# Will this change to a Trainium2 kernel pass its check?

The kernel runs 3 model parts in a row (pe, gru, lumina) on the 8 cores of one Trainium2 chip. It is written with Tile and Bass and kept as a source tree under src/, which a build step joins into one file. The check builds it, runs it in the instruction-level simulator with the race detector on, and compares the outputs with a reference. The source before the change passes.

## The change

~~~diff
--- a/src/common/sems.py
+++ b/src/common/sems.py
@@ -34,8 +34,8 @@
                     bank.append(Sem(tc, f"{engine}_{i}"))
                 assert not hasattr(self, name), name
                 setattr(self, name, bank[i].rebase())
-def close(nc, a, s, done, engines, early=(), dram=(), most=None, late=()):
-    named = [n for _, names in early for n in names]
+def close(nc, a, s, done, engines, early=(), dram=(), most=None, late=(), but=()):
+    named = [n for _, names in early for n in names] + list(but)
     for sem, names in early:
         done[(sem.sem, sem.n)] = a.whole(*names)
     if most:
--- a/src/lumina/mlp.py
+++ b/src/lumina/mlp.py
@@ -8,10 +8,11 @@
 def wires(tc):
     left = tc.alloc_semaphore("hid_left")
     return [Wire(tc, f"hid{m}", left) for m in CHUNKS]
-def hidden(nc, a, t, s, stream, tk, k):
+def hidden(nc, a, t, s, stream, tk, rows, k):
     if k == 0:
         for ticket in tk["lw_gu"]:
             stream.need(nc.tensor, ticket)
+        rows.need(nc.tensor)
     m, u = k // 2, k % 2
     s.sg.wait(nc.tensor, k - 1)
     s.hd.wait(nc.tensor, k - 1)
--- a/src/lumina/proj.py
+++ b/src/lumina/proj.py
@@ -5,9 +5,10 @@
     for odd in range(2):
         last = nc.vector.tensor_copy(t["lrb"][64 * odd : 64 * odd + 64, :, :], t["lrecv"][64:128, odd::2, 1, :])
     s.rb.up(last)
-def project(nc, a, t, s, stream, tk):
+def project(nc, a, t, s, stream, tk, heads):
     for ticket in tk["lw_o"]:
         stream.need(nc.tensor, ticket)
+    heads.need(nc.tensor)
     for i in range(12):
         if i == 8:
             s.rb.wait(nc.tensor, 1)
@@ -30,7 +31,7 @@
 def deal(nc, a, t, s):
     s.pr.wait(nc.tensor, 1)
     s.xm.wait(nc.tensor, 1)
-    s.px.up(nc.tensor.matmul(a.bank(7, c.W), lhsT=t["lperm"][:, :], rhs=t["lxm"][:, :], start=True, stop=True))
+    s.px.up(nc.tensor.matmul(a.bank(3, c.W), lhsT=t["lperm"][:, :], rhs=t["lxm"][:, :], start=True, stop=True))
     s.px.wait(nc.scalar, 1)
-    s.xs.up(nc.scalar.copy(t["lxs"][:, :], a.bank(7, c.W)))
+    s.xs.up(nc.scalar.copy(t["lxs"][:, :], a.bank(3, c.W)))
 
--- a/src/lumina/sections.py
+++ b/src/lumina/sections.py
@@ -48,28 +48,24 @@
             qkv.store_values(nc, a, t, s, u)
         attention.divide(nc, a, t, s)
         close(nc, a, s, done, "dve act pe", [(s.sd, ["lsend"])], [every])
-def early_rows(tc, a, t, k, stream, tk):
+def arrive(tc, wire):
+    s = Sems(tc, f"arrive_{wire.name}", own="fin")
+    done = {}
+    with tc.tile_critical(name=f"arrive_{wire.name}", done=done):
+        wire.need(tc.nc.sync)
+        s.fin.up(tc.nc.sync.drain(fusable=True))
+        done[(s.fin.sem, s.fin.n)] = []
+def project(tc, a, t, k, ins, stream, tk, heads, rows, x):
     nc = tc.nc
-    s = Sems(tc, "le", own="yp fin", pe="pe")
-    done = {}
-    a.used.clear()
-    with tc.tile_critical(name="gru_early_rows", done=done):
-        gru_out.early(nc, a, t, k, s, stream, tk)
-        gru_out.store_early(nc, a, t, s)
-        s.pe.wait(nc.sync, 1)
-        close(nc, a, s, done, "act pe", [(s.yp, ["gyp"])])
-def project(tc, a, t, k, ins, stream, tk, heads):
-    nc = tc.nc
-    s = Sems(tc, "lo", own="ho xs fin", pe="pj fm mp px", act="rl rp mr", dve="rb m4 xt xm st fi fo hs hr m1 pr")
+    s = Sems(tc, "lo", own="ho xs yp fin", pe="pj fm mp px pe", act="rl rp mr", dve="rb m4 xt xm st fi fo hs hr m1 pr")
     done = {}
     a.used.clear()
     with tc.tile_critical(name="lumina_projection", done=done):
-        tk["lw_down"] = [load.mlp_down(nc, t, ins, stream, 0)]
-        heads.need(nc.vector, nc.tensor)
+        heads.need(nc.vector)
         proj.pair_up(nc, t, s)
         s.m1.up(nc.vector.memset(t["lone"][:, :], 1.0))
         proj.permutation(nc, t, k, s)
-        proj.project(nc, a, t, s, stream, tk)
+        proj.project(nc, a, t, s, stream, tk, heads)
         proj.add(nc, a, t, s, stream, tk)
         ln.stats(nc, t, s, t["lxm"][:, :])
         ln.mix(nc, a, t, k, s, 2)
@@ -79,18 +75,26 @@
         ln.turn(nc, s, t["lh2_own"][:, :, :], t["lh2"][:, :])
         proj.deal(nc, a, t, s)
         mod.spread_own(nc, a, t, s)
-        warm(nc, a, t, 14, 5)
-        close(nc, a, s, done, "dve pe act", [(s.ho, ["lh2_own"]), (s.xs, ["lxs"])])
+        s.ho.wait(nc.gpsimd, 1)
+        rows.put(nc, t["lh2_all"][:, :, :, :], t["lh2_own"][:, :, :], repeat="R p q i -> S p R q i")
+        s.xs.wait(nc.gpsimd, 1)
+        x.put(nc, t["lx_all"][:, :], t["lxs"][:, :], rearrange="R (S i) f -> S (R i) f")
+        gru_out.early(nc, a, t, k, s, stream, tk)
+        gru_out.store_early(nc, a, t, s)
+        warm(nc, a, t, 6, 5)
+        for wire, names in ((rows, ["lh2_own", "lh2_all"]), (x, ["lxs", "lx_all"])):
+            done[(wire.left, wire.n)] = a.whole(*names)
+        close(nc, a, s, done, "dve pe act", [(s.yp, ["gyp"])], but=["lh2_own", "lh2_all", "lxs", "lx_all"])
 def last(tc, a, t, k, ins, stream, tk, rows, chunks, x):
     nc = tc.nc
     s = Sems(tc, "lm", own="hd y0 y1 fin", pe="pg pd", act="sg", dve="yt")
     done = {}
     a.used.clear()
     with tc.tile_critical(name="lumina_mlp", done=done):
-        rows.need(nc.tensor, nc.sync)
-        tk["lw_down"].append(load.mlp_down(nc, t, ins, stream, 1))
+        rows.need(nc.sync)
+        tk["lw_down"] = [load.mlp_down(nc, t, ins, stream, half) for half in range(2)]
         for i in mlp.STEPS:
-            mlp.hidden(nc, a, t, s, stream, tk, i)
+            mlp.hidden(nc, a, t, s, stream, tk, rows, i)
             mlp.silu(nc, a, t, s, i)
             mlp.multiply(nc, a, t, s, i)
         for m in mlp.CHUNKS:
--- a/src/schedule.py
+++ b/src/schedule.py
@@ -64,14 +64,11 @@
         tc.no_sync_barrier()
         heads.send(tc, (t["lrecv"][:, :, :, :], t["lsend"][:, :, :, :]), rearrange="R p S n i -> S p R n i")
         tc.no_sync_barrier()
-        sections.early_rows(tc, a, t, k, stream, tk)
+        sections.arrive(tc, heads)
         for buf in (y0_g, y0_e):
             pe_out.store(nc, buf, outs[0], pid == 0)
         tc.no_sync_barrier()
-        sections.project(tc, a, t, k, ins, stream, tk, heads)
-        tc.no_sync_barrier()
-        rows2.send(tc, (t["lh2_all"][:, :, :, :], t["lh2_own"][:, :, :]), repeat="R p q i -> S p R q i")
-        x.send(tc, (t["lx_all"][:, :], t["lxs"][:, :]), rearrange="R (S i) f -> S (R i) f")
+        sections.project(tc, a, t, k, ins, stream, tk, heads, rows2, x)
         tc.no_sync_barrier()
         first.send(2, gru_out.sends(t, y1), [y1[:, :]])
     tc.no_sync_barrier()
~~~

## Review

The diff moves the early GRU rows into the section lumina_projection and issues the rows and x sends inside it through put. This look opens src/lumina/sections.py around those hunks: which sections surround it, and which semaphores and tiles does the old early_rows use?

~~~text
$ cat -n src/lumina/sections.py | sed -n '1,80p'
1	from src.common.sems import Sems, close
2	from src.common.warm import warm
3	from src.gru import out as gru_out
4	from src.lumina import attention, ln, load, mlp, mod, proj, qkv
5	def attend(tc, a, t, k, ins, stream, tk, every, rows):
6	    nc = tc.nc
7	    s = Sems(tc, "la", own="sd fin", pe="pj pv ms st2 po mp", act="q0 lr rs ex ln rc mr", dve="h2 on vs sq qg tt ro gr")
8	    done = {}
9	    a.used.clear()
10	    with tc.tile_critical(name="lumina_attention", done=done):
11	        tk |= load.rows(nc, t, every, stream)
12	        tk["lw_o"] += [load.w_o_rest(nc, t, ins, stream, 0)] + load.w_o(nc, t, ins, stream, range(2, 8))
13	        rows.need(nc.tensor)
14	        for j in range(3):
15	            qkv.project(nc, a, t, s, j)
16	        qkv.means_and_turns(nc, a, t, k, s, (0, 1))
17	        qkv.values(nc, a, t, s, 0)
18	        qkv.means_and_turns(nc, a, t, k, s, (2,))
19	        qkv.values(nc, a, t, s, 1)
20	        for h in range(3):
21	            attention.scores(nc, a, t, s, h)
22	        warm(nc, a, t, 4)
23	        for h in range(3):
24	            attention.weigh(nc, a, t, s, h)
25	        s.gr.wait(nc.tensor, 1)
26	        for i in range(3):
27	            mod.spread_rows(nc, a, t, s, stream, tk, i)
28	        for j in range(3):
29	            qkv.add_bias(nc, a, t, s, j)
30	        qkv.root(nc, a, t, k, s, (0, 1))
31	        qkv.root(nc, a, t, k, s, (2,))
32	        for i in range(2):
33	            attention.exponentials(nc, a, t, s, i)
34	        attention.invert(nc, a, t, s)
35	        for i in range(3):
36	            mod.store_rows(nc, a, t, s, i)
37	        s.gr.up(nc.vector.tensor_copy(t["lgroup"][:, :].rearrange("k (g m) -> k g m", g=4), k.ident32[0:4, 0:4].unsqueeze(2).broadcast_to([4, 4, 32])))
38	        s.on.up(nc.vector.memset(t["lV"][:, :, :], 1.0))
39	        nc.vector.memset(t["lsend"][0:64, :, 1, :], 0.0)
40	        s.on.wait(nc.vector, 1)
41	        rows.need(nc.vector)
42	        qkv.spread(nc, t, s)
43	        for j in range(3):
44	            qkv.scale_square(nc, t, s, j)
45	        qkv.turn(nc, a, t, s, (0, 1))
46	        qkv.turn(nc, a, t, s, (2,))
47	        for u in range(2):
48	            qkv.store_values(nc, a, t, s, u)
49	        attention.divide(nc, a, t, s)
50	        close(nc, a, s, done, "dve act pe", [(s.sd, ["lsend"])], [every])
51	def early_rows(tc, a, t, k, stream, tk):
52	    nc = tc.nc
53	    s = Sems(tc, "le", own="yp fin", pe="pe")
54	    done = {}
55	    a.used.clear()
56	    with tc.tile_critical(name="gru_early_rows", done=done):
57	        gru_out.early(nc, a, t, k, s, stream, tk)
58	        gru_out.store_early(nc, a, t, s)
59	        s.pe.wait(nc.sync, 1)
60	        close(nc, a, s, done, "act pe", [(s.yp, ["gyp"])])
61	def project(tc, a, t, k, ins, stream, tk, heads):
62	    nc = tc.nc
63	    s = Sems(tc, "lo", own="ho xs fin", pe="pj fm mp px", act="rl rp mr", dve="rb m4 xt xm st fi fo hs hr m1 pr")
64	    done = {}
65	    a.used.clear()
66	    with tc.tile_critical(name="lumina_projection", done=done):
67	        tk["lw_down"] = [load.mlp_down(nc, t, ins, stream, 0)]
68	        heads.need(nc.vector, nc.tensor)
69	        proj.pair_up(nc, t, s)
70	        s.m1.up(nc.vector.memset(t["lone"][:, :], 1.0))
71	        proj.permutation(nc, t, k, s)
72	        proj.project(nc, a, t, s, stream, tk)
73	        proj.add(nc, a, t, s, stream, tk)
74	        ln.stats(nc, t, s, t["lxm"][:, :])
75	        ln.mix(nc, a, t, k, s, 2)
76	        ln.unmix(nc, a, t, s, 2)
77	        ln.rstd(nc, t, k, s)
78	        ln.normalize_second(nc, t, s)
79	        ln.turn(nc, s, t["lh2_own"][:, :, :], t["lh2"][:, :])
80	        proj.deal(nc, a, t, s)
~~~

The lines show that early_rows used its own Sems le with yp, fin and pe, and that its close call names the engines act and pe and pairs yp with gyp. The diff now runs gru_out.early after proj.deal on a.bank(3). This look, from the early and store_early calls, asks: which banks, operands and semaphores do those functions of src/gru/out.py use?

~~~text
$ cat -n src/gru/out.py | sed -n '1,60p'
1	from concourse import mybir
2	from src.common.arena import BF
3	from src.gru import config as c
4	ALU = mybir.AluOpType
5	HALVES = ((0, 512), (512, 256))
6	def half(a, n):
7	    return a.bank(7, HALVES[n][1], rows=slice(64 * n, 64 * n + 64))
8	def early(nc, a, t, k, s, stream, tk):
9	    pe = nc.tensor
10	    for ticket in tk["gb_o"]:
11	        stream.need(pe, ticket)
12	    for n, (at, w) in enumerate(HALVES):
13	        pe.matmul(half(a, n), lhsT=k.ident[0:64, 0:64], rhs=t["y_g"][0:64, at : at + w], start=True, stop=False, skip_group_check=True)
14	        pe.matmul(half(a, n), lhsT=t["ones"][0:1, 0:64], rhs=t["gb_o"][:, at : at + w], start=False, stop=False, skip_group_check=True)
15	    for q in range(c.K):
16	        for n, (at, w) in enumerate(HALVES):
17	            last = pe.matmul(half(a, n), lhsT=t["gst"][:, q, 0:64], rhs=t["gw_o"][:, q, at : at + w], start=False, stop=q == c.K - 1, skip_group_check=True)
18	    s.pe.up(last)
19	def store_early(nc, a, t, s):
20	    s.pe.wait(nc.scalar, 1)
21	    for n, (at, w) in enumerate(HALVES):
22	        s.yp.up(nc.scalar.copy(t["gyp"][:, at : at + w], half(a, n)))
23	def last(nc, a, t, s, stream, tk):
24	    for ticket in tk["gw_o"]:
25	        stream.need(nc.tensor, ticket)
26	    s.r.wait(nc.tensor, c.STEPS)
27	    for q in range(c.K):
28	        s.hm.wait(nc.tensor, 2 * c.STEPS + 1 + q // 3)
29	        for g in range(c.FOLD):
30	            last = nc.tensor.matmul(a.bank(0, c.W, rows=slice(32 * g, 32 * g + 32)), lhsT=t["gst"][:, q, 64:96], rhs=t["gw_o"][:, q, c.W * g : c.W * g + c.W], start=q == 0, stop=q == c.K - 1, skip_group_check=True)
31	    s.pl.up(last)
32	def unfold(nc, a, t, s):
33	    s.yl.wait(nc.tensor, 1)
34	    for half in range(2):
35	        last = nc.tensor.matmul(a.bank(3, c.W, at=c.W * half), lhsT=t["gpick"][:, half, :], rhs=t["gy4"][:, :], start=True, stop=True, skip_group_check=True)
36	    s.pu.up(last)
37	def picks(nc, t, k, s):
38	    for half in range(2):
39	        pick = k.ident.rearrange("p (j b i) -> p j b i", j=2, b=2)[:, :, half, :]
40	        s.se.up(nc.vector.tensor_copy(t["gpick"][:, half, :].rearrange("p (d j i) -> p d j i", d=2, j=2), pick.unsqueeze(1).broadcast_to([128, 2, 2, 32])))
41	def store_unfolded(nc, a, t, s):
42	    s.pu.wait(nc.scalar, 1)
43	    s.yu.up(nc.scalar.copy(t["gyl"][:, :], a.bank(3, 2 * c.W)))
44	def residual(nc, t, s, stream, tk):
45	    v = nc.vector
46	    for ticket in tk["gb4"] + tk["gx4"]:
47	        stream.need(v, ticket)
48	    s.rs.up(v.tensor_tensor(out=t["gx4"][:, :], in0=t["gx4"][:, :], in1=t["gb4"][:, :], op=ALU.add))
49	def add_last(nc, a, t, s):
50	    s.pl.wait(nc.vector, 1)
51	    s.rs.wait(nc.vector, 1)
52	    s.yl.up(nc.vector.tensor_tensor(out=t["gy4"][:, :], in0=a.bank(0, c.W), in1=t["gx4"][:, :], op=ALU.add))
53	def buffer(nc):
54	    return nc.dram_tensor("y1_all", [c.STEPS * 128, c.D], BF)
55	def sends(t, buf):
56	    rows = buf[:, :].rearrange("(t r i) f -> r t i f", t=c.STEPS, r=8)
57	    out = [(lambda rank: rows[rank, 0:4], t["gyp"][:, :])]
58	    for g in range(2):
59	        cols = slice(2 * c.W * g, 2 * c.W * g + 2 * c.W)
60	        out.append((lambda rank, cols=cols: rows[rank, 4:6, :, cols], t["gyl"][32 * g : 32 * g + 32, :]))
~~~

early writes bank 7 through half at lines 7 and 13 to 17, so it shares bank 7 with whoever uses it in lumina_projection; line 18 raises pe and line 20 waits for it on scalar. This look, from the proj hunk in the diff, asks which banks project, add, permutation and deal use in src/lumina/proj.py.

~~~text
$ cat -n src/lumina/proj.py | sed -n '1,37p'
1	from concourse import mybir
2	from src.lumina import config as c
3	ALU = mybir.AluOpType
4	def pair_up(nc, t, s):
5	    for odd in range(2):
6	        last = nc.vector.tensor_copy(t["lrb"][64 * odd : 64 * odd + 64, :, :], t["lrecv"][64:128, odd::2, 1, :])
7	    s.rb.up(last)
8	def project(nc, a, t, s, stream, tk):
9	    for ticket in tk["lw_o"]:
10	        stream.need(nc.tensor, ticket)
11	    for i in range(12):
12	        if i == 8:
13	            s.rb.wait(nc.tensor, 1)
14	        left = t["lrecv"][:, i, 0, :] if i < 8 else t["lrb"][:, i - 8, :]
15	        w = t[("lw_o0", "lw_o1", "lw_ob")[i // 4]][:, i % 4, :]
16	        for g in range(4):
17	            last = nc.tensor.matmul(a.bank(0, c.W, rows=slice(32 * g, 32 * g + 32)), lhsT=left, rhs=w[:, c.W * g : c.W * g + c.W], start=i == 0, stop=i == 11, skip_group_check=True)
18	    s.pj.up(last)
19	def add(nc, a, t, s, stream, tk):
20	    v = nc.vector
21	    s.m4.up(v.tensor_scalar(t["mod4"][:, :], t["mod4"][:, :], 1.0, None, ALU.add))
22	    s.pj.wait(v, 1)
23	    s.xt.up(v.tensor_tensor(out=t["lt32"][:, :], in0=a.bank(0, c.W), in1=t["mod2"][:, :], op=ALU.mult))
24	    s.xt.wait(v, 1)
25	    s.xm.up(v.tensor_tensor(out=t["lxm"][:, :], in0=t["gyl"][:, :], in1=t["lt32"][:, :], op=ALU.add))
26	    s.xm.wait(v, 1)
27	def permutation(nc, t, k, s):
28	    cut = lambda x, pattern: x.rearrange(pattern, g=4, t=2)
29	    s.pr.up(nc.vector.tensor_copy(cut(t["lperm"][:, :], "p (t g i) -> p t g i"), cut(k.ident32[:, :], "p (g t i) -> p t g i")))
30	def deal(nc, a, t, s):
31	    s.pr.wait(nc.tensor, 1)
32	    s.xm.wait(nc.tensor, 1)
33	    s.px.up(nc.tensor.matmul(a.bank(7, c.W), lhsT=t["lperm"][:, :], rhs=t["lxm"][:, :], start=True, stop=True))
34	    s.px.wait(nc.scalar, 1)
35	    s.xs.up(nc.scalar.copy(t["lxs"][:, :], a.bank(7, c.W)))
~~~

project and add use bank 0; deal used bank 7 and now bank 3, copied by scalar at line 35. This look, from the a.bank calls in the diff, searches src/ for bank calls to see: which bank do ln.mix, ln.unmix, mod.spread_own and warm use, and do they take 3 or 7?

~~~text
$ grep -rnE 'bank\(|warm\(|def bank|def whole|close\(' src
src/pe/proj.py:6:    return a.bank(n, rows=slice(0, 96)) if own == "g" else a.bank(2)
src/pe/proj.py:16:        s.ls.up(nc.tensor.matmul(a.bank(4 + n), lhsT=t["ones"][0:1, :], rhs=t["ls_a"][:, 512 * n : 512 * n + 512], start=True, stop=True))
src/pe/proj.py:18:        s.la.up(nc.scalar.copy(t["ls_all"][:, 512 * n : 512 * n + 512], a.bank(4 + n)))
src/pe/proj.py:33:                pe.matmul(a.bank(2, rows=slice(64 * f, 64 * f + 64)), lhsT=t["ones"][0:1, 0:64], rhs=t["lb_o"][:, 512 * f : 512 * f + 512], start=False, stop=False, skip_group_check=True)
src/pe/proj.py:42:                last = nc.tensor.matmul(a.bank(2, rows=slice(64 * f, 64 * f + 64)), lhsT=t["recv"][:, ch, c.G :], rhs=t["w_o"][:, ch, 512 * f : 512 * f + 512], start=False, stop=ch == 7, skip_group_check=True)
src/pe/mlp.py:15:    ps = a.bank(UP_BANKS[m % 4], 160)
src/pe/mlp.py:21:    s.ge.up(nc.scalar.activation(t["hid"][:, m, :], a.bank(UP_BANKS[m % 4], 160), AF.Gelu_apprx_tanh, bias=t["vec"][:, 16 + m : 17 + m]))
src/pe/mlp.py:32:    return a.bank(2 + i % 2, 96, at=96 * (i // 2))
src/pe/mlp.py:51:        last = nc.tensor.matmul(a.bank(6, rows=slice(64 * n, 64 * n + 64)), lhsT=t["hid"][:, i, 96:160], rhs=t["w_down"][:, i, 512 * n : 512 * n + 512], start=i == 0, stop=False, skip_group_check=True)
src/pe/mlp.py:58:            last = nc.tensor.matmul(a.bank(bank, rows=slice(64 * n, 64 * n + 64)), lhsT=t["ones"][0:1, 0:64], rhs=t[x][:, 512 * n : 512 * n + 512], start=bank == 5, stop=True, skip_group_check=True)
src/pe/mlp.py:61:    s.yc.up(nc.scalar.copy(t["tmp_e"][:, :], a.bank(5)))
src/pe/mlp.py:65:    s.fy.wait(v, s.fy.up(v.tensor_tensor(out=t["tmp_e"][:, :], in0=a.bank(6), in1=t["tmp_e"][:, :], op=ALU.mult)))
src/pe/front.py:36:                warm(nc, a, t, i, 7)
src/pe/front.py:118:        close(nc, a, s, done, "dve act pe pool", [(s.fg, ["flag", "send"])])
src/pe/attention_true_max.py:20:                ps = a.bank(h, w)
src/pe/attention_true_max.py:37:                nc.tensor.matmul(a.bank(pair + h, Q, at=Q * kt), lhsT=t["K"][head(h), 128 * j : 128 * j + 128], rhs=t["Q"][head(h), q], start=True, stop=False)
src/pe/attention_true_max.py:38:                nc.tensor.matmul(a.bank(pair + h, Q, at=Q * kt), lhsT=t["ones"][row, :], rhs=t["nmT"][row, :], start=False, stop=True)
src/pe/attention_true_max.py:40:        nc.scalar.activation(p, a.bank(pair, 1024), AF.Exp, scale=c.SCALE)
src/pe/attention_true_max.py:44:                nc.tensor.matmul(a.bank(bank, Q, at=Q * h), lhsT=t["V"][:, j, 64 * h : 64 * h + 128], rhs=p[:, 512 * h + Q * kt : 512 * h + Q * kt + Q],
src/pe/attention_true_max.py:48:        nc.vector.reciprocal(rc, a.bank(bank, Q, rows=head(1 - h), at=Q * h))
src/pe/attention_true_max.py:50:        attend.weigh(nc, out, cut(a.bank(bank, Q, rows=head(h), at=Q * h)), cut(rc))
src/pe/ln_m.py:34:    s.fm.up(norm.fold_mix(nc, a.bank(3, 2), k.mix2, mv(t, "e")))
src/pe/ln_m.py:37:    s.fo.up(nc.vector.tensor_copy(mv(t, "e"), a.bank(3, 2)))
src/pe/ln_m.py:87:        last = nc.tensor.transpose(a.bank(6 + half, 96, at=96 * ch), x, k.ident32[0:96, 0:96])
src/pe/ln_m.py:95:        s.xm.up(v.tensor_tensor(out=t["xT"][:, cut, :], in0=a.bank(6 + half, 384).rearrange("p (c r) -> p c r", c=4), in1=shift, op=ALU.add))
src/pe/ln_a.py:10:            last = nc.tensor.matmul(a.bank(5, 1, at=8 * j + ch), lhsT=t["gb_row"][:, j, ch :: c.K], rhs=t["ones"][0:1, 0:1], start=True, stop=True, skip_group_check=True)
src/pe/ln_a.py:14:    nc.vector.tensor_copy(t["gain"][:, :], a.bank(5, 8))
src/pe/ln_a.py:15:    s.vec.up(nc.vector.tensor_copy(t["gb_a"][:, :], a.bank(5, 8, at=8)))
src/pe/ln_a.py:24:            pe.matmul(a.bank(6, 1, at=m), lhsT=t["wraw"][:, m, ch, :], rhs=b_a[:, ch : ch + 1], start=ch == 0, stop=False)
src/pe/ln_a.py:25:        pe.matmul(a.bank(6, 1, at=m), lhsT=t["braw"][:, m, :], rhs=one, start=False, stop=True)
src/pe/ln_a.py:26:    row = a.bank(6, 128, rows=slice(0, 1), at=64)
src/pe/ln_a.py:33:    nc.scalar.copy(t["beff"][:, 0:2], a.bank(6, 2))
src/pe/ln_a.py:34:    s.be.up(nc.scalar.copy(t["bvrow"][0:1, :], a.bank(6, 128, rows=slice(0, 1), at=64)))
src/pe/attention.py:29:            last = nc.tensor.matmul(a.bank(pair_of(n) + h, Q, at=Q * kt), lhsT=t["K"][head(h), 128 * j : 128 * j + 128], rhs=t["Q"][head(h), q], start=True, stop=True, skip_group_check=True)
src/pe/attention.py:36:    s.ex.up(nc.scalar.activation(t["PT"][:, n % 3, :], a.bank(pair_of(n), 1024), AF.Exp, bias=t["ksm"][:, BIAS + u : BIAS + u + 1], scale=c.SCALE))
src/pe/attention.py:48:            last = nc.tensor.matmul(a.bank(2 + b % 2, Q, at=Q * h), lhsT=t["V"][:, j, 64 * h : 64 * h + 128], rhs=t["PT"][:, n % 3, 512 * h + Q * kt : 512 * h + Q * kt + Q],
src/pe/attention.py:63:        s.cl.up(v.tensor_scalar(cl[head(h)], a.bank(bank, Q, rows=head(1 - h), at=Q * h), FLOOR, None, ALU.max))
src/pe/attention.py:79:        s.nd.up(attend.weigh(nc, out, cut(a.bank(bank, Q, rows=head(h), at=Q * h)), cut(rc[head(h)])))
src/pe/attention.py:84:    warm(nc, a, t, 7)
src/pe/attention.py:87:    s.fl.up(nc.tensor.matmul(a.bank(0, 128, rows=slice(0, 1)), lhsT=t["fm"][:, 5:6], rhs=k.ident32[:, :], start=True, stop=True))
(126 lines in all)
~~~

The printed 40 lines cover src/pe and do not reach the lumina modules, so the banks of ln, mod and warm stay open. This look takes the question to src/lumina/ln.py: which bank do ln.mix and ln.unmix use, and does a second writer or reader of bank 3 or 7 appear there?

~~~text
$ grep -rnE 'bank\(|BANK|def |wait\(nc\.tensor' src/lumina/ln.py
6:def stats(nc, t, s, x):
13:def mix(nc, a, t, k, s, bank):
14:    s.fi.wait(nc.tensor, s.fi.count())
15:    s.fm.up(norm.fold_mix(nc, a.bank(bank, 2), k.mix4, t["lmv"][:, 0:2]))
16:def unmix(nc, a, t, s, bank):
18:    s.fo.up(nc.vector.tensor_copy(t["lmv"][:, 0:2], a.bank(bank, 2)))
21:def rstd(nc, t, k, s):
26:def normalize(nc, t, s, out, x):
29:def turn(nc, s, out, h):
32:def normalize_second(nc, t, s):
~~~

The grep over src/ stopped inside src/pe, so the banks of mod.spread_own, named in the diff, were not shown. This look opens src/lumina/mod.py: which bank does spread_own write, who reads it, and what does it wait for?

~~~text
$ cat -n src/lumina/mod.py | sed -n '1,60p'
1	from concourse import mybir
2	from src.common import exchange
3	from src.common.arena import F32
4	from src.lumina import config as c
5	AF = mybir.ActivationFunctionType
6	ALU = mybir.AluOpType
7	def turn_cond(nc, a, t, k, s, stream, tk):
8	    stream.need(nc.tensor, tk["cond"])
9	    s.qt.up(nc.tensor.transpose(a.bank_bf(6, 12), t["lvrow"][:, :], k.ident[0:12, 0:12]))
10	def silu(nc, a, t, s):
11	    s.qt.wait(nc.scalar, 1)
12	    s.qs.up(nc.scalar.activation(t["condb"][:, :], a.bank_bf(6, 12), AF.Silu))
13	def product(nc, a, t, s, stream, tk, chunks):
14	    for ch in chunks:
15	        stream.need(nc.tensor, tk["w_mod"][ch // 4])
16	        for n in range(3):
17	            last = nc.tensor.matmul(a.bank(7, c.W, rows=slice(32 * n, 32 * n + 1)), lhsT=t["condb"][:, ch : ch + 1], rhs=t["w_mod"][:, ch, c.W * n : c.W * n + c.W], start=ch == 0, stop=False)
18	def bias(nc, a, t, s, stream, tk):
19	    for n in range(3):
20	        row = slice(32 * n, 32 * n + 1)
21	        stream.need(nc.tensor, tk["b_mod"][n])
22	        last = nc.tensor.matmul(a.bank(7, c.W, rows=row), lhsT=t["ones"][row, 0:1], rhs=t["bmod"][row, :], start=False, stop=True)
23	    s.mb.up(last)
24	def store(nc, a, t, s):
25	    s.mb.wait(nc.scalar, 1)
26	    for n in range(3):
27	        row = slice(32 * n, 32 * n + 1)
28	        s.mv.up(nc.scalar.copy(t["modv"][row, :], a.bank(7, c.W, rows=row)))
29	def gather(tc, t):
30	    every = tc.nc.dram_tensor("mod_all", [8, 3, c.W], F32)
31	    exchange.gather(tc, every[:, :, :], t["modv"][0:65:32, :], "R p f -> S R p f")
32	    return every[:, :, :]
33	def load_halves(nc, t, every, stream):
34	    flat = every.rearrange("r o f -> (r o f)")[0 : 2 * c.D]
35	    return stream.load(nc.sync, t["modrow"][:, :], flat.rearrange("(r f) -> r f", r=4))
36	def columns(nc, a, t, k, s, stream, ticket):
37	    stream.need(nc.tensor, ticket)
38	    chunks = t["modrow"][:, :].rearrange("r (p q) -> r q p", q=c.K1)
39	    for q in range(c.K1):
40	        last = nc.tensor.transpose(a.bank(0, 4, at=4 * q), chunks[:, q, :], k.ident32[0:4, 0:4])
41	    s.mt.up(last)
42	def store_columns(nc, a, t, s):
43	    s.mt.wait(nc.vector, 1)
44	    ps = a.bank(0, 4 * c.K1).rearrange("p (q n h) -> p n h q", q=c.K1, n=2)
45	    cut = lambda x: x.rearrange("p (h q) -> p h q", h=2)
46	    nc.vector.tensor_copy(cut(t["modb"][:, :]), ps[:, 0])
47	    s.mc.up(nc.vector.tensor_scalar(cut(t["scaleT"][:, :]), ps[:, 1], 1.0, None, ALU.add))
48	def spread_rows(nc, a, t, s, stream, tk, i):
49	    for ticket in tk["mod_rows"]:
50	        stream.need(nc.tensor, ticket)
51	    s.mp.up(nc.tensor.matmul(a.bank(5 + i, c.W), lhsT=t["lgroup"][:, :], rhs=t["lmods"][:, i, :], start=True, stop=True))
52	def store_rows(nc, a, t, s, i):
53	    s.mp.wait(nc.scalar, i + 1)
54	    s.mr.up(nc.scalar.copy(t[f"mod{2 + i}"][:, :], a.bank(5 + i, c.W)))
55	def spread_own(nc, a, t, s):
56	    s.m1.wait(nc.tensor, 1)
57	    s.mp.up(nc.tensor.matmul(a.bank(6, c.W), lhsT=t["lone"][:, :], rhs=t["lm5row"][:, :], start=True, stop=True))
58	    s.mp.wait(nc.scalar, s.mp.count())
59	    s.mr.up(nc.scalar.copy(t["lm5"][:, :], a.bank(6, c.W)))
~~~

spread_own writes bank 6 and unmix and mix use bank 2, so the lines read so far put 0, 2, 3, 6 and 7 to lumina_projection; warm's bank stays open. The diff also replaces send by put and reads wire.left and wire.n. This look asks where Wire, put, need, send and left are defined in src/.

~~~text
$ grep -rnE 'class Wire|Wire\(|def (put|need|send|warm|mlp_down|rebase|load|whole|sends)\b|\.left|rows2|\.clear\(' src
src/pe/front.py:95:    a.used.clear()
src/pe/mlp_section.py:12:    a.used.clear()
src/pe/back.py:10:    a.used.clear()
src/gru/section.py:15:    a.used.clear()
src/gru/out.py:55:def sends(t, buf):
src/schedule.py:34:    rows, heads, rows2, x = (exchange.Wire(tc, n) for n in ("rows", "heads", "rows2", "x"))
src/schedule.py:73:        rows2.send(tc, (t["lh2_all"][:, :, :, :], t["lh2_own"][:, :, :]), repeat="R p q i -> S p R q i")
src/schedule.py:78:    l_out.send(tc, t, lambda: sections.last(tc, a, t, k, ins, stream, tk, rows2, chunks, x))
src/common/first.py:15:    def send(self, i, sends, wholes, lanes=0xFFFF):
src/common/warm.py:1:def warm(nc, a, t, n, bank=7, times=4):
src/common/arena.py:42:    def whole(self, *names):
src/common/stream.py:7:    def load(self, queue, out, in_, **how):
src/common/stream.py:20:    def need(self, engine, ticket):
src/common/rope.py:1:def load(stream, queue, source, csrow, j, blocks):
src/common/exchange.py:16:class Wire:
src/common/exchange.py:19:        self.came, self.left = tc.alloc_semaphore(f"{name}_came"), left or tc.alloc_semaphore(f"{name}_left")
src/common/exchange.py:20:    def put(self, nc, recv, send, **pattern):
src/common/exchange.py:21:        nc.gpsimd.remote_dma_broadcast_einops(recv, send, remote_sem=self.came, local_sem=self.left, **pattern)
src/common/exchange.py:23:    def send(self, tc, *pairs, **pattern):
src/common/exchange.py:28:            done[(self.left, self.n)] = list({x.tensor.name: x.tensor.ap() for pair in pairs for x in pair}.values())
src/common/exchange.py:29:    def need(self, *engines):
src/common/sems.py:7:    def rebase(self):
src/common/sems.py:26:        cls.banks.clear()
src/build.py:158:def load(name):
src/lumina/sections.py:9:    a.used.clear()
src/lumina/sections.py:55:    a.used.clear()
src/lumina/sections.py:65:    a.used.clear()
src/lumina/sections.py:88:    a.used.clear()
src/lumina/sections.py:100:        done[(chunks[0].left, sum(wire.n for wire in chunks))] = []
src/lumina/mlp.py:10:    return [Wire(tc, f"hid{m}", left) for m in CHUNKS]
src/lumina/mlp.py:32:def send(nc, t, s, wire, m):
src/lumina/load.py:25:def mlp_down(nc, t, ins, stream, half):
src/lumina/out.py:3:def send(tc, t, body):
~~~

warm takes bank 7 by default, but the diff passes 5; each Wire has its own left unless one is given. Line 34 of src/schedule.py builds heads, rows2 and x. This look opens src/common/exchange.py to ask how put, send and need count, and what send releases compared with the diff's done entries.

~~~text
$ cat -n src/common/exchange.py | sed -n '1,50p'
1	ALL = [list(range(8))]
2	def nothing():
3	    return None
4	def scatter(tc, pairs, pattern="R p S f -> S p R f", body=nothing):
5	    with tc.collective(replica_groups=ALL, shared_outs=[r for r, _ in pairs], sems=len(pairs)) as cc:
6	        made = body()
7	        for (recv, send), sem in zip(pairs, cc.sems):
8	            n = cc.remote_dma_broadcast_einops(recv, send, remote_sem=sem, rearrange=pattern)
9	            cc.wait_inc(sem, n, acquire=[recv])
10	    return made
11	def gather(tc, recv, send, pattern="R p f -> S p R f", hold=False, body=nothing):
12	    with tc.collective(replica_groups=ALL, shared_outs=[recv], sems=1) as cc:
13	        body()
14	        n = cc.remote_dma_broadcast_einops(recv, send, remote_sem=cc.sems[0], repeat=pattern)
15	        return cc.wait_inc(cc.sems[0], n, acquire=[recv], block_collective=hold)
16	class Wire:
17	    def __init__(self, tc, name, left=None):
18	        self.name, self.n = name, 0
19	        self.came, self.left = tc.alloc_semaphore(f"{name}_came"), left or tc.alloc_semaphore(f"{name}_left")
20	    def put(self, nc, recv, send, **pattern):
21	        nc.gpsimd.remote_dma_broadcast_einops(recv, send, remote_sem=self.came, local_sem=self.left, **pattern)
22	        self.n += 16
23	    def send(self, tc, *pairs, **pattern):
24	        done = {}
25	        with tc.tile_critical(name=f"send_{self.name}", done=done):
26	            for recv, send in pairs:
27	                self.put(tc.nc, recv, send, **pattern)
28	            done[(self.left, self.n)] = list({x.tensor.name: x.tensor.ap() for pair in pairs for x in pair}.values())
29	    def need(self, *engines):
30	        for engine in engines:
31	            engine.wait_ge(self.came, self.n)
~~~

Of src/schedule.py the search printed lines 34, 73 and 78 and the diff one hunk, so the full order of sections and the arena's tiles stay open. This look opens src/schedule.py around its wires and sends, named in the diff: which sections and loads stand before, between and after arrive and project, and with which barriers?

~~~text
$ cat -n src/schedule.py | sed -n '22,90p'
22	    a = Arena(nc)
23	    k = Consts(tc, a)
24	    t = a.place(PE_PLAN)
25	    a.place(LUMINA_EARLY)
26	    a.place(GRU_PLAN)
27	    a.place(LUMINA_PLAN)
28	    nc.vector.memset(t["ones"][:, :], 1.0)
29	    nc.vector.memset(t["V"][:, :, 64:128], 1.0)
30	    k.early(nc)
31	    k.sums(nc)
32	    tc.no_sync_barrier()
33	    stream = Stream(tc)
34	    rows, heads, rows2, x = (exchange.Wire(tc, n) for n in ("rows", "heads", "rows2", "x"))
35	    chunks = mlp.wires(tc)
36	    def before_mix():
37	        tk = front.section(tc, a, t, k, ins, stream)
38	        tc.no_sync_barrier()
39	        load.own_rows(nc, t, ins)
40	        pid = nc.sync.partition_id()
41	        tc.no_sync_barrier()
42	        attention_true_max.again(tc, a, t, k)
43	        return tk, (pid, nc.scalar.partition_id())
44	    tk, (pid, pid_act) = exchange.scatter(tc, [(t["recv"][:, :, :], t["send"][:, :, :])], body=before_mix)
45	    back.section(tc, a, t, k, ins, stream, tk)
46	    every = mod.gather(tc, t)
47	    mlp_section.section(tc, a, t, k, ins, stream, tk, every)
48	    tc.no_sync_barrier()
49	    (y0_g, y0_e), y1 = pe_out.buffers(nc), gru_out.buffer(nc)
50	    flag = l_true_max.load_flag(nc, t)
51	    tc.no_sync_barrier()
52	    with to_first(tc, [x[:, :] for x in (y0_g, y0_e, y1)], 3, "y") as first:
53	        gru_section.section(tc, a, t, k, ins, stream, tk)
54	        tc.no_sync_barrier()
55	        first.send(0, pe_out.send_g(t, y0_g), [y0_g[:, :]], QUIET)
56	        tc.no_sync_barrier()
57	        rows.send(tc, (t["hn_all"][:, :, :, :], t["hn_own"][:, :, :]), repeat="R p q i -> S p R q i")
58	        tc.no_sync_barrier()
59	        first.send(1, pe_out.send_e(t, y0_e), [y0_e[:, :]])
60	        tc.no_sync_barrier()
61	        sections.attend(tc, a, t, k, ins, stream, tk, every, rows)
62	        l_load.own_mod5(nc, t, every, pid)
63	        l_true_max.again(tc, a, t, k, flag)
64	        tc.no_sync_barrier()
65	        heads.send(tc, (t["lrecv"][:, :, :, :], t["lsend"][:, :, :, :]), rearrange="R p S n i -> S p R n i")
66	        tc.no_sync_barrier()
67	        sections.early_rows(tc, a, t, k, stream, tk)
68	        for buf in (y0_g, y0_e):
69	            pe_out.store(nc, buf, outs[0], pid == 0)
70	        tc.no_sync_barrier()
71	        sections.project(tc, a, t, k, ins, stream, tk, heads)
72	        tc.no_sync_barrier()
73	        rows2.send(tc, (t["lh2_all"][:, :, :, :], t["lh2_own"][:, :, :]), repeat="R p q i -> S p R q i")
74	        x.send(tc, (t["lx_all"][:, :], t["lxs"][:, :]), rearrange="R (S i) f -> S (R i) f")
75	        tc.no_sync_barrier()
76	        first.send(2, gru_out.sends(t, y1), [y1[:, :]])
77	    tc.no_sync_barrier()
78	    l_out.send(tc, t, lambda: sections.last(tc, a, t, k, ins, stream, tk, rows2, chunks, x))
79	    tc.no_sync_barrier()
80	    nc.sync.dma_start(out=outs[1][:, :], in_=y1[:, :], cond=pid == 0, max_dma_last_dim=2048)
81	    l_out.store(nc, t, outs[2], (pid == 0, pid_act == 0))
~~~

put adds 16 to n and send keyed left as the diff does. Early is now issued after project's code. Open hazards: project's tiles over y_g, gst, gw_o or gb_o; the ho and xs counts on gpsimd; rows.need at k 0; lw_down tickets. From these names: where do they lie, and how does ln.turn raise ho?

~~~text
$ grep -rnE '^ *\(?["'"'"'](y_g|gst|gw_o|gb_o|gyp|ones|lxs|lxm|lh2|lh2_own|lh2_all|lx_all|lrb|lone|lperm|lt32|lm5|lmv|lw_down)["'"'"']|^(PE_PLAN|LUMINA_EARLY|GRU_PLAN|LUMINA_PLAN|STEPS|CHUNKS)\b|s\.ho\.|at\(\"(gw_o|gst|y_g|lxs|lh2)' src
src/pe/config.py:8:STEPS, SEQ = 6, 16
src/pe/mlp.py:7:CHUNKS = (6, 7, 0, 1, 2, 3, 4, 5)
src/pe/attention_true_max.py:6:CHUNKS = ((0, 512), (512, 512), (1024, 256))
src/pe/plan.py:57:    "ones": ("D", 64000, (128, 128), BF),
src/pe/plan.py:65:    "y_g": ("D", 28672, (96, 1024), BF),
src/gru/plan.py:5:    "gw_o": ("B", 55296, (128, 6, 768), BF),
src/gru/plan.py:15:    "gst": ("D", 43008, (128, 6, 112), BF),
src/gru/plan.py:23:    "gb_o": ("D", 51200, (1, 768), BF),
src/gru/plan.py:26:    "gyp": ("D", 61440, (64, 768), BF),
src/lumina/mlp.py:6:CHUNKS, STEPS = range(4), range(8)
src/lumina/plan.py:20:    "lmv": ("D", 4064, (128, 4), F32),
src/lumina/plan.py:34:    "lw_down": ("A", 36864, (128, 32, 384), BF),
src/lumina/plan.py:38:    "lone": ("C", 6656, (1, 128), F32),
src/lumina/plan.py:40:    "lrb": ("C", 8704, (128, 4, 32), BF),
src/lumina/plan.py:41:    "lperm": ("C", 8960, (128, 128), F32),
src/lumina/plan.py:42:    "lxs": ("C", 9472, (128, 384), F32),
src/lumina/plan.py:47:    "lt32": ("D", 10240, (128, 384), F32),
src/lumina/plan.py:48:    "lxm": ("D", 11776, (128, 384), F32),
src/lumina/plan.py:68:    "lh2_all": ("A", 12288, (128, 8, 12, 32), BF),
src/lumina/plan.py:72:    "lh2": ("A", 32256, (128, 384), BF),
src/lumina/plan.py:73:    "lh2_own": ("A", 33024, (128, 12, 32), BF),
src/lumina/plan.py:78:    "lx_all": ("B", 24576, (128, 384), F32),
src/lumina/plan.py:79:    "lm5": ("B", 26112, (128, 384), F32),
src/lumina/ln.py:31:    s.ho.up(nc.vector.transpose(out, h.rearrange("p (i q) -> p q i", q=out.shape[1])))
~~~

By those plan lines, early's y_g, gst, gb_o and gyp lie in D from 28672 up and gw_o in B from 55296, clear of the printed project tiles lt32, lxm, lm5, lx_all; mod4 was not printed. turn raises ho in line 31. This look opens src/common/sems.py: how do pe, ho, xs and fin count, and what does close release?

~~~text
$ cat -n src/common/sems.py | sed -n '1,60p'
1	ENGINES = {"pe": "tensor", "act": "scalar", "dve": "vector", "pool": "gpsimd"}
2	class Sem:
3	    def __init__(self, tc, name):
4	        self.sem = tc.alloc_semaphore(name)
5	        self.n = self.base = 0
6	        self.seen = {}
7	    def rebase(self):
8	        self.base = self.n
9	        return self
10	    def count(self):
11	        return self.n - self.base
12	    def up(self, inst, by=1):
13	        inst.then_inc(self.sem, by)
14	        self.n += by
15	        return self.count()
16	    def wait(self, engine, value):
17	        key = str(engine.engine)
18	        value += self.base
19	        if value > self.base and value > self.seen.get(key, 0):
20	            engine.wait_ge(self.sem, value)
21	            self.seen[key] = value
22	class Sems:
23	    banks = {}
24	    @classmethod
25	    def start(cls):
26	        cls.banks.clear()
27	    def __init__(self, tc, section, own="", **by_engine):
28	        for name in own.split():
29	            setattr(self, name, Sem(tc, f"{section}_{name}"))
30	        for engine, names in by_engine.items():
31	            bank = self.banks.setdefault(engine, [])
32	            for i, name in enumerate(names.split()):
33	                if i == len(bank):
34	                    bank.append(Sem(tc, f"{engine}_{i}"))
35	                assert not hasattr(self, name), name
36	                setattr(self, name, bank[i].rebase())
37	def close(nc, a, s, done, engines, early=(), dram=(), most=None, late=()):
38	    named = [n for _, names in early for n in names]
39	    for sem, names in early:
40	        done[(sem.sem, sem.n)] = a.whole(*names)
41	    if most:
42	        done[(most.sem, most.n)] = a.touched(*named, *late)
43	    for e in engines.split():
44	        s.fin.up(getattr(nc, ENGINES[e]).drain(fusable=True))
45	    done[(s.fin.sem, s.fin.n)] = (a.whole(*late) if most else a.touched(*named)) + list(dram)
~~~

own semaphores are fresh, bank semaphores stay on one engine. But early used to precede ho through PE and ACT order; now ho lets rows2 go first, so a peer's MLP chunk, sent by mlp.send, may arrive while early still reads. Which tile does that put write, and which tiles lie in B and D there?

~~~text
$ grep -rnE '\.put\(|hid[a-z0-9_]*"|_all": \(|_need\(|\.need\(nc\.(tensor|sync|vector)\)|"(mod4|lrecv|lsend)": \(|": \("B", (3[5-9]|[4-6][0-9])[0-9]{3}|": \("D", (2[0-9]|[3-6][0-9])[0-9]{3}' src/lumina
src/lumina/sections.py:13:        rows.need(nc.tensor)
src/lumina/sections.py:41:        rows.need(nc.vector)
src/lumina/mlp.py:9:    left = tc.alloc_semaphore("hid_left")
src/lumina/mlp.py:31:    s.hd.up(nc.vector.tensor_tensor(out=t["lhid"][:, m, 4 * u : 4 * u + 4, :], in0=four(a.bank(2 * (k % 2) + 1, 128)), in1=four(t["lsg"][:, k, :]), op=ALU.mult))
src/lumina/mlp.py:34:    wire.put(nc, t["lhid_all"][:, m, :, :], t["lhid"][:, m, :, :], rearrange="R p S f -> S p R f")
src/lumina/mlp.py:38:    wire.need(nc.tensor)
src/lumina/mlp.py:41:            last = nc.tensor.matmul(a.bank(4 + h, HALF), lhsT=t["lhid_all"][:, m, r, :], rhs=t["lw_down"][:, 4 * r + m, HALF * h : HALF * h + HALF], start=m + r == 0, stop=m + r == 10)
src/lumina/plan.py:5:    "bmod": ("D", 64512, (65, 384), BF),
src/lumina/plan.py:12:    "modrow": ("D", 42112, (4, 768), F32),
src/lumina/plan.py:21:    "lbv": ("D", 64512, (1, 192), BF),
src/lumina/plan.py:22:    "lgp": ("D", 64256, (1, 128), BF),
src/lumina/plan.py:26:    "lwqkv": ("D", 31744, (128, 6, 576), BF),
src/lumina/plan.py:31:    "lw_ob": ("B", 39936, (128, 4, 1536), BF),
src/lumina/plan.py:46:    "mod4": ("D", 7168, (128, 384), F32),
src/lumina/plan.py:50:    "hn_own": ("D", 27520, (128, 6, 32), BF),
src/lumina/plan.py:51:    "hn_all": ("D", 22528, (128, 8, 6, 32), BF),
src/lumina/plan.py:66:    "lsend": ("A", 58016, (128, 8, 2, 32), BF),
src/lumina/plan.py:67:    "lrecv": ("B", 52224, (128, 8, 2, 32), BF),
src/lumina/plan.py:68:    "lh2_all": ("A", 12288, (128, 8, 12, 32), BF),
src/lumina/plan.py:70:    "lhid": ("A", 22528, (128, 4, 8, 128), BF),
src/lumina/plan.py:74:    "lhid_all": ("B", 44032, (128, 4, 8, 128), BF),
src/lumina/plan.py:75:    "lout0": ("B", 60416, (128, 1536), BF),
src/lumina/plan.py:76:    "ly0": ("B", 63488, (128, 192), BF),
src/lumina/plan.py:77:    "ly1": ("B", 63872, (128, 192), BF),
src/lumina/plan.py:78:    "lx_all": ("B", 24576, (128, 384), F32),
~~~

The last lines show that mlp.send writes lhid_all, B 44032 for 4*8*128*2 = 8192 bytes, so up to 52224. gw_o starts at B 55296, and the other tiles of early lie in D, so the chunk misses them; lhid_all overlaps the upper part of lw_ob, which project reads before ho. lout0 overlaps gw_o. Does the check on the changed kernel agree that these orders suffice?

## Verdict

1. The change runs gru_out.early after proj.deal, issues the rows2 and x puts inside lumina_projection, and loads both halves of lw_down in lumina_mlp.
2. Banks: early fills bank 7 (out.py:7). deal moves to bank 3; project uses 0, mix 2, spread_own 6, warm 5. Bank 7 has no second user among them. Closed.
3. Sends: gpsimd waits for ho (ln.py:31) before the rows2 put and for xs (proj.py:35) before the x put. own semaphores are fresh (sems.py:28-29). The diff releases sources and destinations on wire.left, as send did (exchange.py:28). Closed.
4. Heaviest risk: early formerly preceded ho on PE and ACT. Now a peer can receive rows2 and return an MLP chunk while early reads. lhid_all is B 44032-52224; gw_o starts at B 55296, and y_g, gst, gb_o and gyp lie in D. It overlaps the upper part of lw_ob (B 39936-52224), whose matmuls precede pj, xt, xm and so ho. Closed.
5. lout0 (B 60416) overlaps gw_o. A peer's result needs this core's chunk, whose hidden matmuls follow early on PE. l_out.send was not read, so this is likely ordered.
6. The printed project tiles lt32, lxm, mod4 and lmv end below y_g at D 28672. The tiles of ln.stats were not all printed: open, low weight.
7. arrive makes sync wait for heads, already sent. A cycle is unlikely. Stream tickets for lw_down were not read: open, low weight.

Forecast: passes.

## The check

~~~text
tile_stack_pe_gru_lumina.py: 49 modules, 2289 lines
Relative error of output 0 in the simulator: 3.136e-03
Relative error of output 1 in the simulator: 4.228e-03
Relative error of output 2 in the simulator: 4.836e-03
1 passed
~~~

## What the pass rests on

The check printed 1 passed, so the orders suffice, but it does not show which one matters. In the lines read, PE issues deal, spread_own and early without waiting for xs, the ACT copy of deal's bank. This patch asks whether the move of deal from bank 7 to bank 3 in src/lumina/proj.py carries the change.

deal's result lies in bank 3, so early, which PE issues soon after, can fill bank 7 through half (out.py:7) while ACT still copies deal's result into lxs. PE waits for m1 in spread_own, not for the ACT copy that raises xs. With deal back on bank 7, the first matmuls of early overwrite the bytes that this copy reads, and nothing orders the two. The race detector should report the ACT read against the PE write.

~~~diff
--- a/src/lumina/proj.py
+++ b/src/lumina/proj.py
@@ -31,7 +31,7 @@
 def deal(nc, a, t, s):
     s.pr.wait(nc.tensor, 1)
     s.xm.wait(nc.tensor, 1)
-    s.px.up(nc.tensor.matmul(a.bank(3, c.W), lhsT=t["lperm"][:, :], rhs=t["lxm"][:, :], start=True, stop=True))
+    s.px.up(nc.tensor.matmul(a.bank(7, c.W), lhsT=t["lperm"][:, :], rhs=t["lxm"][:, :], start=True, stop=True))
     s.px.wait(nc.scalar, 1)
-    s.xs.up(nc.scalar.copy(t["lxs"][:, :], a.bank(3, c.W)))
+    s.xs.up(nc.scalar.copy(t["lxs"][:, :], a.bank(7, c.W)))
 
~~~

The build likely succeeds; the run likely stops with a RaceCondition on PSUM bank 7, between the ACT copy of deal into lxs and the first matmuls of early on PE.

~~~text
tile_stack_pe_gru_lumina.py: 49 modules, 2289 lines
E   concourse.bass_interp.WorkerRaceCondition: Worker process crashed during simulation: 1 (exit code 1), 2 (exit code 1), 3 (exit code 1), 4 (exit code 1), 5 (exit code 1), 6 (exit code 1), 7 (exit code 1), 8 (exit code 1)
E   Worker 1 raised bass_rust.PsumBankConflict: PSUM bank conflict (core 0): PE WRITE(banks67) and the earlier Activation READ(banks67) both use PSUM bank 7, partitions 0-31, and nothing orders them: the earlier instruction is Activation instruction #170 and engine PE is only synchronized with Activation instructions through #167. Two engines may not access one 2048-byte PSUM bank within the same 32-partition quadrant at the same time, reads included and whether or not their bytes overlap (here partitions 0-127 on Activation and 0-63 on PE): the bank is one single-ported RAM per partition and the hardware does not arbitrate. On trn2 the NEFF runs to completion and NRT reports TRAINIUM_NC_ERROR_TYPE_PSUM_COLLISION (NRT_EXEC_COMPLETED_WITH_ERR, code 1004), a colliding read can return corrupted data and a colliding Activation or DVE write is mostly dropped; measured for every pairing of a PE write, an Activation read or write and a DVE read or write in one block, clean across quadrants and across banks. Order the two with a semaphore wait, or put them on different banks. (neuron-cc's sc
E   Prior Instruction I-4744 : ACT TensorCopy wait:S[la_fin]>=3 out=[dt.float32@timed_kernel/lxs_232_set:[[384, 128], [1, 384]]] in=[dt.float32@banks67_set+512:[[1024, 128], [1, 384]]]  update:S[lo_xs]++1 layer=timed_kernel
E   Current Instruction I-4753 :  PE Matmult wait:S[g_yg]>=2 out=[dt.float32@banks67_set+512:[[1024, 64], [1, 512]]] in=[dt.bfloat16@timed_kernel/y_g_168_set:[[1024, 64], [1, 512]], dt.bfloat16@timed_kernel/cst_94_set:[[384, 64], [1, 64]]] start_tensor_calc=True stop_tensor_calc=False tile_size=(64, 64) tile_position=(0, 0)  layer=timed_kernel
E   Prior READ AP: PhysicalAccessPattern(ap=[[1024, 128], [1, 384]], offset=512, dtype=dt.float32, dynamic_ap_info=None, memref='banks67', memsetref='banks67_set', shape_register=None, bass_ap=None)
E   Current WRITE AP: PhysicalAccessPattern(ap=[[1024, 64], [1, 512]], offset=512, dtype=dt.float32, dynamic_ap_info=None, memref='banks67', memsetref='banks67_set', shape_register=None, bass_ap=None)
E   Prior Instruction Traceback:
E     File "test_sim_stack_pe_gru_lumina.py", line 1161, in test_tile_stack_pe_gru_lumina
E       _rtest()
E     File "test_sim_stack_pe_gru_lumina.py", line 867, in test_tile_stack_pe_gru_lumina
E       _ret = tile_stack_pe_gru_lumina_kernel(tc, ins, outs)
E     File "src/main.py:8, in tile_stack_pe_gru_lumina_kernel
E       schedule__run(tc, ins, outs)
E     File "src/schedule.py:71, in schedule__run
E       lumina_sections__project(tc, a, t, k, ins, stream, tk, heads, rows2, x)
E     File "src/lumina/sections.py:76, in lumina_sections__project
E       lumina_proj__deal(nc, a, t, s)
E     File "src/lumina/proj.py:36, in lumina_proj__deal
E       s.xs.up(nc.scalar.copy(t["lxs"][:, :], a.bank(7, lumina_config__W)))
E   Current Instruction Traceback:
E     File "test_sim_stack_pe_gru_lumina.py", line 1161, in test_tile_stack_pe_gru_lumina
E       _rtest()
E     File "test_sim_stack_pe_gru_lumina.py", line 867, in test_tile_stack_pe_gru_lumina
E       _ret = tile_stack_pe_gru_lumina_kernel(tc, ins, outs)
E     File "src/main.py:8, in tile_stack_pe_gru_lumina_kernel
E       schedule__run(tc, ins, outs)
E     File "src/schedule.py:71, in schedule__run
E       lumina_sections__project(tc, a, t, k, ins, stream, tk, heads, rows2, x)
E     File "src/lumina/sections.py:82, in lumina_sections__project
E       gru_out__early(nc, a, t, k, s, stream, tk)
E     File "src/gru/out.py:13, in gru_out__early
E       pe.matmul(gru_out__half(a, n), lhsT=k.ident[0:64, 0:64], rhs=t["y_g"][0:64, at : at + w], start=True, stop=False, skip_group_check=True)
E   (The other workers' errors are in this exception's `raised`, and on stderr.)
1 failed
~~~

## Why

In the changed kernel, deal (src/lumina/proj.py) puts its result in PSUM bank 3, and ACT copies it from there into lxs, raising xs. PE goes on to early (src/gru/out.py), which writes bank 7, with no wait for xs in the printed lines. Putting deal back on bank 7 was the only edit of the failing run: PsumBankConflict named early's first matmul and the earlier ACT copy into lxs, with nothing ordering them. The runs do not isolate the gpsimd waits on ho and xs, the releases on wire.left, or the placement of lhid_all clear of gw_o. To carry away: bank 7 shared by deal and early held in the source before, where early stood in a section of its own ahead of deal's, and failed where, inside one section, early's PE write followed the ACT read of deal's result unordered, while separate banks held.

Read before the verdict: src/lumina/sections.py:1-80, src/gru/out.py:1-60, src/lumina/proj.py:1-37, src/lumina/mod.py:1-60, src/common/exchange.py:1-50, src/schedule.py:22-90, src/common/sems.py:1-60.
